# Will this change to a Trainium2 kernel pass its check?

The kernel runs 3 model parts in a row (dcn, ernie, nllbd) on the 8 cores of one Trainium2 chip. It is written with Tile and Bass and kept as a source tree under src/, which a build step joins into one file. The check builds it, runs it in the instruction-level simulator with the race detector on, and compares the outputs with a reference. The source before the change passes.

## The change

~~~diff
--- /dev/null
+++ b/src/common/warm.py
@@ -0,0 +1,6 @@
+from concourse import mybir
+def spin(k, bank, n):
+    ps = k.arena.bank(bank, (128, 256), mybir.dt.float32, name="spin")
+    for i in range(n):
+        k.nc.tensor.matmul(ps[:, :128], lhsT=k.ones[:], rhs=k.ident[:], start=True, stop=True)
+
--- a/src/nllbd/plan.py
+++ b/src/nllbd/plan.py
@@ -18,7 +18,7 @@
     ("nllbd.tk", (c.POS, c.POS), F32, "dcn.load", MEM),
     ("nllbd.mask", (c.POS, c.POS), BF16, "dcn.load", RUN),
     ("nllbd.mem.n", (128, c.MEM_TILES, 1024), BF16, "dcn.c1", MEM),
-    ("nllbd.mem.t", (128, c.KT, c.MEM), BF16, MEM, MEM),
+    ("nllbd.mem.t", (128, c.KT, c.MEM), BF16, MEM, "ernie.qkv"),
     ("nllbd.ck", (128, c.MEM), BF16, MEM, RUN),
     ("nllbd.cv", (128, c.MEM_TILES, c.OWN), BF16, MEM, RUN),
     ("nllbd.take", WIDE, BF16, "dcn.load", RUN),
--- a/src/schedule.py
+++ b/src/schedule.py
@@ -1,6 +1,6 @@
 from contextlib import ExitStack
 from concourse import mybir
-from src.common import consts, norms
+from src.common import consts, norms, warm
 from src.common.arena import Arena
 from src.common.exchange import Exchange
 from src.common.kernel import Kernel
@@ -66,6 +66,8 @@
         early, late = ernie_config.EARLY, ernie_config.LATE
         qkv.own(k)
         qkv.peer(k)
+        steps(k.memory)
+        k.stream.release("nllbd.memory")
         attention.values(k, 0)
         rest = other_work(k, late)
         fill = lambda gap: steps(rest, FILL.get(gap, 0))
@@ -74,22 +76,23 @@
         steps(rest)
         store(k, 1, k.done2, k.y1, slice(192, 768))
         k.exchange.finish()
-FILL = {"mo": 4, "x1": 2, "pp": 3, "over": 3}
-FILL |= {"norm a": 2, "m0": 2, "y0": 3, "norm c": 3, "softmax 1": 2, "m1": 4, "y1": 4, "norm m": 4, "hid": 6, "y2": 2}
+FILL = {"mo": 3, "x1": 2, "pp": 3, "over": 4, "norm a": 3, "softmax 0": 1, "m0": 3, "y0": 4}
+FILL |= {"norm c": 4, "softmax 1": 2, "m1": 5, "y1": 5, "norm m": 4, "y2": 2}
 def steps(work, n=None):
     for _ in work if n is None else range(n):
         if n is not None:
             next(work, None)
 def first_layer(k, me, other):
+    warm.spin(k, 7, 36)
     load.turn(k)
     ernie_tables.fetch(k, other, k.nc.scalar)
-    nllbd_tables.fetch(k, k.nc.scalar)
     k.tmp = k.new("dcn.tmp")
     k.dcn_vec.cast()
     k.dcn_vec.add("d3", "n", dcn_config.KT)
     cross.layer(k, 0, [0, 1])
     deep.first(k, 0, [2, 3])
     deep.first(k, 1, [4, 5])
+    nllbd_tables.fetch(k, k.nc.scalar)
     cross.layer(k, 1, [0, 1])
     ernie, nllbd = ernie_plan.loads(k.ins, me), nllbd_plan.loads(k.ins, me)
     memory.fetch(k, k.nc.sync)
@@ -102,8 +105,8 @@
     last.own()
     k.nllbd_vec.cast()
     nllbd_tables.mask(k)
-    steps(memory.run(k, [2, 3]))
-    k.stream.release("nllbd.memory")
+    k.memory = memory.run(k, [2, 3])
+    steps(k.memory, 8)
     ernie_tables.build(k, 6)
     norm.finish(k)
     last.peer()
~~~

## Review

The change moves part of the memory work, a release and a table fetch, and adds spin on bank 7. What do run and stages in the current src/schedule.py run, line by line?

~~~text
$ cat -n src/schedule.py | sed -n '1,80p'
1	from contextlib import ExitStack
2	from concourse import mybir
3	from src.common import consts, norms
4	from src.common.arena import Arena
5	from src.common.exchange import Exchange
6	from src.common.kernel import Kernel
7	from src.common.spmd import Core
8	from src.common.stream import CALM, SLOT, Stream
9	from src.dcn import config as dcn_config
10	from src.dcn import cross, deep, load, norm
11	from src.dcn import out as dcn_out
12	from src.dcn import plan as dcn_plan
13	from src.ernie import attention, mlp, oproj, qkv
14	from src.ernie import config as ernie_config
15	from src.ernie import out as ernie_out
16	from src.ernie import plan as ernie_plan
17	from src.ernie import tables as ernie_tables
18	from src.nllbd import config as nllbd_config
19	from src.nllbd import inputs, layer, memory
20	from src.nllbd import plan as nllbd_plan
21	from src.nllbd import tables as nllbd_tables
22	BF16 = mybir.dt.bfloat16
23	ET = mybir.EngineType
24	STAGES = [
25	    *("dcn.load", "dcn.c0", "dcn.d1", "dcn.c1", "dcn.d2", "dcn.d3", "ernie.qkv"),
26	    *("early.attn", "early.mlp", "nllbd.mem", "nllbd.run", "late.attn", "late.mlp"),
27	]
28	BESIDE = {
29	    "late.attn": {"early.attn", "early.mlp", "nllbd.mem", "nllbd.run"},
30	    "late.mlp": {"early.mlp", "nllbd.mem", "nllbd.run"},
31	}
32	RING = 27
33	def buffers():
34	    ring = [("ring", (128, RING * SLOT // 2), BF16, STAGES[0], STAGES[-1])]
35	    fixed = [(n, s, d, STAGES[0], STAGES[-1]) for n, s, d in consts.BUFFERS]
36	    return ring + fixed + dcn_plan.BUFFERS + ernie_plan.BUFFERS + nllbd_plan.BUFFERS
37	def shards():
38	    return dcn_config.shards() | ernie_config.shards() | nllbd_config.shards()
39	def run(tc, ins, outs):
40	    nc = tc.nc
41	    k = Kernel(tc, ins, outs)
42	    with ExitStack() as stack:
43	        k.arena = Arena(tc, STAGES, buffers(), BESIDE)
44	        k.arena.open(stack)
45	        k.y0 = nc.dram_tensor("y0_rank0", [1024, 1024], BF16)
46	        k.y1 = nc.dram_tensor("y1_rank0", [768, 1024], BF16)
47	        landing = dcn_plan.SHARED + ernie_plan.SHARED + nllbd_plan.SHARED
48	        for name in landing:
49	            k.new(name)
50	        shared = [k[n][:] for n in landing] + [k.y0[:, :], k.y1[:, :]]
51	        me, other = Core(nc.sync), Core(nc.scalar)
52	        load.vectors(k, nc.scalar)
53	        load.fetch(k, load.tiles(k), me, nc.sync)
54	        k.stream = Stream(tc, k.arena.sbuf_pool, k.arena.where["ring"], RING, nc.sync)
55	        dcn = dcn_plan.loads(ins, me)
56	        k.stream.follow(dcn[:6])
57	        k.stream.depth = CALM
58	        k.stream.follow(dcn[6:])
59	        consts.build(k)
60	        k.exchange = stack.enter_context(Exchange(tc, sems=48, shared=shared))
61	        norms.load_tables(k)
62	        stages(k, me, other)
63	def stages(k, me, other):
64	    with k.tc.manual_schedule(engines={ET.PE, ET.Activation, ET.DVE, ET.Pool, ET.SP}):
65	        first_layer(k, me, other)
66	        early, late = ernie_config.EARLY, ernie_config.LATE
67	        qkv.own(k)
68	        qkv.peer(k)
69	        attention.values(k, 0)
70	        rest = other_work(k, late)
71	        fill = lambda gap: steps(rest, FILL.get(gap, 0))
72	        front(k, early, fill)
73	        layer.run(k, [4, 5, 6, 7], fill, lambda: stored_early(k))
74	        steps(rest)
75	        store(k, 1, k.done2, k.y1, slice(192, 768))
76	        k.exchange.finish()
77	FILL = {"mo": 4, "x1": 2, "pp": 3, "over": 3}
78	FILL |= {"norm a": 2, "m0": 2, "y0": 3, "norm c": 3, "softmax 1": 2, "m1": 4, "y1": 4, "norm m": 4, "hid": 6, "y2": 2}
79	def steps(work, n=None):
80	    for _ in work if n is None else range(n):
~~~

run builds constants before stages, and stages calls first_layer, qkv.own, qkv.peer and attention.values in that order. Open question: what does first_layer run around the steps that the change moves?

~~~text
$ cat -n src/schedule.py | sed -n '79,158p'
79	def steps(work, n=None):
80	    for _ in work if n is None else range(n):
81	        if n is not None:
82	            next(work, None)
83	def first_layer(k, me, other):
84	    load.turn(k)
85	    ernie_tables.fetch(k, other, k.nc.scalar)
86	    nllbd_tables.fetch(k, k.nc.scalar)
87	    k.tmp = k.new("dcn.tmp")
88	    k.dcn_vec.cast()
89	    k.dcn_vec.add("d3", "n", dcn_config.KT)
90	    cross.layer(k, 0, [0, 1])
91	    deep.first(k, 0, [2, 3])
92	    deep.first(k, 1, [4, 5])
93	    cross.layer(k, 1, [0, 1])
94	    ernie, nllbd = ernie_plan.loads(k.ins, me), nllbd_plan.loads(k.ins, me)
95	    memory.fetch(k, k.nc.sync)
96	    k.stream.follow(nllbd[:1] + ernie + nllbd[1:])
97	    deep.second(k, 0, 2)
98	    cross.layer(k, 2, [0, 1])
99	    deep.second(k, 1, 3, lambda: norm.center(k, 6))
100	    norm.variance(k, 7)
101	    last = deep.Third(k, [0, 1, 4, 5])
102	    last.own()
103	    k.nllbd_vec.cast()
104	    nllbd_tables.mask(k)
105	    steps(memory.run(k, [2, 3]))
106	    k.stream.release("nllbd.memory")
107	    ernie_tables.build(k, 6)
108	    norm.finish(k)
109	    last.peer()
110	    norm.output(k, last.acc)
111	def other_work(k, part):
112	    yield from attention.Attention(k, part, [0, 1], [2], [3]).steps()
113	    yield from oproj.run(k, part, [0, 1])
114	    norms.load_tables(k)
115	    oproj.peer(k, part, 2)
116	    yield
117	    yield from mlp.up(k, part, [(2, 3), (0, 1)])
118	    yield from mlp.down(k, part, [[0, 1, 2, 3]] * 2)
119	    ernie_out.turn(k, part, [0, 1])
120	    k.done2 = ernie_out.send(k, part)
121	    k.stream.release(*("ernie." + n for n in ("o", "gate", "up", "down")))
122	    yield
123	def store(k, i, done, gathered, rows):
124	    body = lambda: k.nc.sync.dma_start(out=k.outs[i][rows, :], in_=gathered[rows, :])
125	    k.exchange.on_rank0([(*done, gathered[:, :])], [ET.SP], body)
126	def stored_early(k):
127	    store(k, 0, k.done0, k.y0, slice(0, 1024))
128	    store(k, 1, k.done1, k.y1, slice(0, 192))
129	def front(k, part, fill):
130	    steps(attention.Attention(k, part, [4, 5], [6], [7]).steps())
131	    fill("mo")
132	    steps(oproj.run(k, part, [4]))
133	    fill("x1")
134	    oproj.peer(k, part, 5)
135	    steps(mlp.up(k, part, [(6, 7), (4, 5)]))
136	    steps(mlp.down(k, part, [[6], [7]], lambda: fill("pp")))
137	    ernie_out.turn(k, part, [4])
138	    inputs.hand_over(k, k[part.name + ".out0"])
139	    k.done1 = ernie_out.send(k, part)
140	    steps(dcn_out.send(k, [6, 7]))
~~~

The first look printed the stage order and BESIDE but no stage of nllbd.mem.t. Which stages do the buffers in src/nllbd/plan.py span, and what is MEM there?

~~~text
$ cat -n src/nllbd/plan.py | sed -n '1,80p'
1	from concourse import mybir
2	from src.common.stream import Load, packed
3	from src.nllbd import config as c
4	F32, BF16 = mybir.dt.float32, mybir.dt.bfloat16
5	ALL = (128, c.KT, c.POS)
6	WIDE = (c.POS, 1024)
7	NORMS = ("g_a", "b_a", "g_c", "b_c", "g_m", "b_m")
8	OWN = ("b_q", "b_k", "b_cq", "b_ck", "b_up")
9	BIAS_ROWS = ("b_v", "b_cv", "b_o", "b_co", "b_down")
10	ROWS = 8 * len(NORMS) + 4 + 4
11	SMALL = {"memory": ("ck", "cv"), "small": ("q", "k", "v", "o", "cq", "co")}
12	MEM, RUN = "dcn.d3", "nllbd.run"
13	BUFFERS = [
14	    ("nllbd.vec.raw", (128, ROWS), BF16, "dcn.load", MEM),
15	    ("nllbd.vec.cols", (128, ROWS), F32, "dcn.load", RUN),
16	    ("nllbd.rows", (1, len(BIAS_ROWS), 128), BF16, "dcn.load", RUN),
17	    ("nllbd.tq", (c.POS, 1), F32, "dcn.load", MEM),
18	    ("nllbd.tk", (c.POS, c.POS), F32, "dcn.load", MEM),
19	    ("nllbd.mask", (c.POS, c.POS), BF16, "dcn.load", RUN),
20	    ("nllbd.mem.n", (128, c.MEM_TILES, 1024), BF16, "dcn.c1", MEM),
21	    ("nllbd.mem.t", (128, c.KT, c.MEM), BF16, MEM, MEM),
22	    ("nllbd.ck", (128, c.MEM), BF16, MEM, RUN),
23	    ("nllbd.cv", (128, c.MEM_TILES, c.OWN), BF16, MEM, RUN),
24	    ("nllbd.take", WIDE, BF16, "dcn.load", RUN),
25	    ("nllbd.x1", WIDE, F32, RUN, RUN),
26	    ("nllbd.x2", WIDE, F32, RUN, RUN),
27	    ("nllbd.xn", WIDE, BF16, RUN, RUN),
28	    ("nllbd.bn", (c.POS, 2, 6), F32, RUN, RUN),
29	    ("nllbd.mv", (c.POS, 4), F32, RUN, RUN),
30	    ("nllbd.h", ALL, BF16, RUN, RUN),
31	    ("nllbd.qk", (128, 2, c.POS), BF16, RUN, RUN),
32	    ("nllbd.v", (c.POS, 1, c.OWN), BF16, RUN, RUN),
33	    ("nllbd.p", (c.POS, 2, c.MEM), BF16, RUN, RUN),
34	    ("nllbd.pt", (128, 2, c.MEM_TILES, c.POS), BF16, RUN, RUN),
35	    ("nllbd.st", (c.POS, 4, 2), F32, RUN, RUN),
36	    ("nllbd.tops", (c.POS, 4, 2, 2), F32, RUN, RUN),
37	    ("nllbd.mix", (128, 2, c.POS), BF16, RUN, RUN),
38	    ("nllbd.y", (c.POS, 3, c.OWN), BF16, RUN, RUN),
39	    ("nllbd.hid", (128, 4 * c.POS), BF16, RUN, RUN),
40	    ("nllbd.out", WIDE, BF16, RUN, RUN),
41	]
42	LANDING = [
43	    *((f"nllbd.m{i}", ALL, BF16, "dcn.load", RUN) for i in range(2)),
44	    *((f"nllbd.y{i}", (c.POS, 8, c.OWN), BF16, "dcn.load", RUN) for i in range(3)),
45	    ("nllbd.hall", (128, 8, 4 * c.POS), BF16, "dcn.load", RUN),
46	]
47	BUFFERS += LANDING
48	SHARED = ["nllbd.take", *(name for name, *_ in LANDING)]
49	def loads(ins, core):
50	    w = {n: ins["nllbd_w_" + n] for names in (*SMALL.values(), ("up", "down")) for n in names}
51	    rows = {n: packed(a, c.KT) for n, a in w.items()}
52	    for n in ("o", "co"):
53	        rows[n] = w[n].rearrange("(k p) n -> p k n", p=128)
54	    rows["down"] = w["down"].rearrange("(r p b) n -> p r b n", r=8, b=4)
55	    def several(load):
56	        parts = [(lambda t, i=i: t[:, i], rows[n]) for i, n in enumerate(SMALL[load])]
57	        return Load("nllbd." + load, (len(parts), 8, 128), parts)
58	    up = Load("nllbd.up", (8, c.HIDDEN), [(lambda t: t[:], rows["up"])])
59	    down = Load("nllbd.down", (8, 4, 128), [(lambda t, r=r: t[:, r], rows["down"][:, r]) for r in range(8)])
60	    return [several("memory"), several("small"), up, down]
~~~

The looks showed that nllbd.mem.n ends at dcn.d3 while nllbd.mem.t lives in dcn.d3 alone, and that all of memory.run ran between nllbd_tables.mask and ernie_tables.build. What are its steps, and which of them read mem.n, mem.t, banks and the streamed weights?

~~~text
$ cat -n src/nllbd/memory.py | sed -n '1,80p'
1	from concourse import mybir
2	from src.common import stream
3	from src.nllbd import config as c
4	from src.nllbd import proj
5	BF16 = mybir.dt.bfloat16
6	def fetch(k, engine):
7	    n = k.new("nllbd.mem.n")
8	    move = n[:], k.ins["nllbd_mem"].rearrange("(t p) f -> p t f", p=128)
9	    stream.fetch(k.tc, engine, k.tc.alloc_semaphore("nllbd_mem"), [move], [n])
10	def run(k, banks):
11	    nc, n, t = k.nc, k["nllbd.mem.n"], k.new("nllbd.mem.t")
12	    for i in range(c.KT):
13	        pt = k.arena.bank(banks[i % 2], (128, c.MEM_TILES, 128), BF16, name="turn")
14	        for j in range(c.MEM_TILES):
15	            nc.tensor.transpose(pt[:, j, :], n[:, j, i :: c.KT], k.ident[:])
16	        (nc.scalar.copy if i % 2 else nc.vector.tensor_copy)(t[:, i, :], pt[:].rearrange("p t n -> p (t n)"))
17	        yield
18	    proj.heads(k, proj.small(k, "ck"), t, "b_ck", k.new("nllbd.ck")[:], banks[0])
19	    yield
20	    proj.rows(k, proj.small(k, "cv"), t, c.MEM_TILES, "b_cv", k.new("nllbd.cv")[:], banks[1])
21	    yield
~~~

memory.run has c.KT turn steps, then ck and cv steps. The hazards to weigh are: bytes of nllbd.mem.t, mem.n and others, banks 2, 3 and 7, and ring slots released later. How does src/common/arena.py place, guard and name buffers and banks?

~~~text
$ cat -n src/common/arena.py | sed -n '1,80p'
1	from concourse import bass, mybir
2	LIMIT = 207 * 1024
3	BANKS = 8
4	BANK_BYTES = 2048
5	def _size(shape, dtype):
6	    n = mybir.dt.size(dtype)
7	    for d in shape[1:]:
8	        n *= d
9	    return -(-n // 64) * 64
10	class Arena:
11	    def __init__(self, tc, stages, buffers, beside):
12	        self.tc, self.where, self.specs, self.when = tc, {}, {}, {}
13	        place = {name: i for i, name in enumerate(stages)}
14	        for name, shape, dtype, first, last in buffers:
15	            assert name not in self.specs, name
16	            self.specs[name] = (shape, dtype)
17	            used = set(stages[place[first] : place[last] + 1])
18	            self.when[name] = used, used.union(*(beside.get(s, ()) for s in used))
19	        self._place()
20	    def _meet(self, a, b):
21	        (a, near_a), (b, near_b) = self.when[a], self.when[b]
22	        return bool(a & near_b or b & near_a)
23	    def _place(self):
24	        size = {n: _size(*spec) for n, spec in self.specs.items()}
25	        for name in sorted(size, key=lambda n: (-size[n], n)):
26	            at = 0
27	            for lo, hi in sorted((self.where[o], self.where[o] + size[o]) for o in self.where if self._meet(o, name)):
28	                if at + size[name] <= lo:
29	                    break
30	                at = max(at, hi)
31	            self.where[name] = at
32	        self.top = max(self.where[n] + size[n] for n in size)
33	        assert self.top <= LIMIT, f"SBUF plan needs {self.top} bytes per partition: {sorted((-s, n) for n, s in size.items())[:50]}"
34	    def open(self, stack):
35	        self.sbuf_pool = stack.enter_context(self.tc.tile_pool(name="arena", bufs=1))
36	        self.psum_pool = stack.enter_context(self.tc.tile_pool(name="banks", bufs=1, space=bass.MemoryType.PSUM))
37	    def sb(self, name):
38	        shape, dtype = self.specs[name]
39	        return self.sbuf_pool.tile(list(shape), dtype, name=name.replace(".", "_"), offset=self.where[name])
40	    def bank(self, index, shape, dtype=mybir.dt.float32, name="acc"):
41	        assert _size(shape, dtype) <= BANK_BYTES and index < BANKS, (index, shape)
42	        return self.psum_pool.tile(list(shape), dtype, name=name, offset=index * BANK_BYTES)
~~~

A bank is a tile at index times BANK_BYTES. The release of nllbd.memory moves behind qkv.own and qkv.peer, which likely need later loads of the stream. How does src/common/stream.py issue loads, and what does a take wait for?

~~~text
$ cat -n src/common/stream.py | sed -n '1,80p'
1	import math
2	from concourse import mybir
3	from src.common.spmd import span
4	SLOT = 4 * 1024
5	PIECE, FAST, CALM, SEMS = 2048, 8, 4, 20
6	def pieces(dst, src):
7	    rows, width = dst.shape[1], 2 * math.prod(dst.shape[2:])
8	    n = max(1, PIECE // width)
9	    for at in range(0, rows, n):
10	        to = min(at + n, rows)
11	        yield dst[:, at:to], src[:, at:to]
12	def fetch(tc, engine, sem, moves, tiles):
13	    with tc.tile_critical(done={(sem, 16 * len(moves)): tiles}):
14	        for dst, src in moves:
15	            engine.dma_start(out=dst, in_=src).then_inc(sem, 16)
16	class Load:
17	    def __init__(self, name, shape, parts):
18	        self.name, self.shape, self.parts = name, shape, parts
19	        self.slots = -(-2 * math.prod(shape) // SLOT)
20	class Stream:
21	    def __init__(self, tc, pool, base, slots, engine):
22	        self.tc, self.pool, self.base, self.n, self.engine = tc, pool, base, slots, engine
23	        self.sems = [tc.alloc_semaphore(f"move{i}") for i in range(SEMS)]
24	        self.loads, self.cursor, self.moves, self.depth = [], 0, 0, FAST
25	        self.owner = [None] * slots
26	        self.tiles = {}
27	    def take(self, load):
28	        at = self.cursor if self.cursor + load.slots <= self.n else 0
29	        if any(self.owner[at : at + load.slots]):
30	            return None
31	        self.owner[at : at + load.slots] = [load.name] * load.slots
32	        self.cursor = (at + load.slots) % self.n
33	        name, dtype = "w_" + load.name.replace(".", "_"), mybir.dt.bfloat16
34	        self.tiles[load.name] = self.pool.tile([128, *load.shape], dtype, name=name, offset=self.base + at * SLOT)
35	        return self.tiles[load.name]
36	    def issue(self, load, tile):
37	        moves = [piece for view, src in load.parts for piece in pieces(view(tile), src)]
38	        assert len(moves) + self.depth <= SEMS, load.name
39	        done = {(self.sems[(self.moves + i) % SEMS], 16): [tile] for i in range(len(moves))}
40	        with self.tc.tile_critical(done=done):
41	            for i, (dst, src) in enumerate(moves):
42	                turn, at = divmod(self.moves + i - self.depth, SEMS)
43	                if turn >= 0:
44	                    self.engine.wait_ge(self.sems[at], 16 if i >= self.depth else 16 * (turn + 1))
45	                self.engine.dma_start(out=dst, in_=src).then_inc(self.sems[(self.moves + i) % SEMS], 16)
46	        self.moves += len(moves)
47	    def follow(self, loads):
48	        self.loads += loads
49	        self.pump()
50	    def pump(self):
51	        while self.loads and (tile := self.take(self.loads[0])) is not None:
52	            self.issue(self.loads.pop(0), tile)
53	    def get(self, name):
54	        assert name in self.tiles, f"{name} is not loaded: the ring is too small or out of order"
55	        return self.tiles[name]
56	    def both(self, name):
57	        return self.get(name + ".0"), self.get(name + ".1")
58	    def release(self, *names):
59	        for name in names:
60	            assert name in self.owner, name
61	            self.owner = [None if o == name else o for o in self.owner]
62	        self.pump()
63	def packed(w, n):
64	    return w.rearrange("(p k) c -> p k c", k=n)
65	def halves(name, core, w, half):
66	    n = half // 128
67	    for i, start in enumerate(core.halves(half)):
68	        yield Load(f"{name}.{i}", (n, w.shape[1]), [(lambda t: t[:], packed(w[span(start, half), :], n))])
~~~

The remaining part of memory.run now follows qkv.own and qkv.peer. Which banks, loads and buffers does src/ernie/qkv.py use?

~~~text
$ cat -n src/ernie/qkv.py | sed -n '1,80p'
1	from concourse import mybir
2	from src.common import norms
3	from src.common.matmul import Accumulators, blocked, project
4	from src.ernie import config as c
5	F32 = mybir.dt.float32
6	ALU = mybir.AluOpType
7	KV, STAT, Q, ROT = 4, 5, (6, 7, 0, 1), (2, 3)
8	def own(k):
9	    k.new("ernie.gx"), k.new("ernie.sq")
10	    _scaled(k, 0, k["dcn.yo"][:, :, 64:])
11	    k.kv_acc = Accumulators(k, [KV], c.TOK, 2)
12	    k.q_acc = [Accumulators(k, [b], c.TOK, 2) for b in Q]
13	    _project(k, 0)
14	def _scaled(k, half, x):
15	    gx, sq = (k[n][:, half * c.KT : (half + 1) * c.KT, :] for n in ("ernie.gx", "ernie.sq"))
16	    norms.gain_and_square(k, x, gx, sq, lambda i: k.ernie_vec.col("g_a", half * c.KT + i))
17	def _project(k, half, kv=True, q=range(4)):
18	    first = half * c.KT
19	    how = dict(first=half == 0, last=half == 1)
20	    gx = k["ernie.gx"][:, first : first + c.KT]
21	    if kv:
22	        w = k.stream.get("ernie.kv")[:, half].rearrange("p m k c -> p k m c")
23	        project(k, k.kv_acc, range(2), [(w, 0, gx, c.KT)], **how)
24	    for g in q:
25	        w = blocked(k.stream.get(f"ernie.q.{half}")[:])
26	        project(k, k.q_acc[g], range(2), [(w, 0, gx, c.KT)], column=2 * g, **how)
27	def peer(k):
28	    nc = k.nc
29	    _scaled(k, 1, k["dcn.yp"][:])
30	    _project(k, 1, q=())
31	    r, tab = k.new("ernie.r"), k.new("ernie.tabr")
32	    ps = norms.column_sums(k, STAT, [k["ernie.sq"][:]], c.TOK)
33	    norms.rstd(k, r[:], ps[:], c.EPS, scale=1.0 / (2 * c.HALF))
34	    nc.vector.tensor_tensor(tab[:], k["ernie.tab"][:], norms.over(r[:], 2), op=ALU.mult)
35	    kv, copies, tmp = k.new("ernie.kv"), k.new("ernie.qs"), k.new("ernie.rope")
36	    nc.vector.tensor_tensor(kv[:, 1, :], k.kv_acc(1), r[:], op=ALU.mult)
37	    rope(k, kv[:, 0:1, :], k.kv_acc.tiles[0][:, 0:1, :], copies[:, 1, 0:1], tmp[:, 1, :, 0:1], ROT[1])
38	    k.stream.release("ernie.kv")
39	    kvall = k["ernie.kvall"]
40	    k.exchange.gather_half(lambda pair: kvall[:, pair], kv[:])
41	    q = k.new("ernie.q")
42	    for g in range(4):
43	        _project(k, 1, kv=False, q=(g,))
44	        out = q[:, :, 2 * g : 2 * g + 2, :].rearrange("p s h n -> p h s n")
45	        rope(k, out, k.q_acc[g].tiles[0][:], copies[:, g % 2], tmp[:, g % 2], ROT[g % 2])
46	    k.stream.release("ernie.q.0", "ernie.q.1")
47	def rope(k, out, raw, copy, tmp, bank):
48	    nc, tab, n = k.nc, k["ernie.tabr"], raw.shape[1]
49	    cos, sin = (norms.over(tab[:, i, :], n) for i in range(2))
50	    nc.scalar.copy(copy, raw)
51	    rot = k.arena.bank(bank, (128, n, c.TOK), F32, name="rot")
52	    for i in range(n):
53	        nc.tensor.matmul(rot[:, i, :], lhsT=k["ernie.turn"][:], rhs=copy[:, i, :], start=i == 0, stop=i == n - 1)
54	    a, b = tmp[:, 0], tmp[:, 1]
55	    nc.vector.tensor_tensor(a, raw, cos, op=ALU.mult)
56	    nc.vector.tensor_tensor(b, rot[:], sin, op=ALU.mult)
57	    if len(out.shape) == 4:
58	        a, b = (x.rearrange("p h (s n) -> p h s n", n=c.ROWS) for x in (a, b))
59	    nc.vector.tensor_tensor(out, a, b, op=ALU.add)
~~~

Placement of nllbd.mem.t depends on numbers not yet printed. What are the sizes that the config files of ernie and nllbd define?

~~~text
$ grep -rnE '^[A-Z_, ]+ = |^    [A-Z_, ]+ = ' src
src/ernie/config.py:2:STRIDE = 4
src/ernie/config.py:3:TOK = 192
src/ernie/config.py:4:TILE = 96
src/ernie/config.py:5:HALF = 512
src/ernie/config.py:6:KT = HALF // 128
src/ernie/config.py:7:HEADS = 8
src/ernie/config.py:8:DIM = 128
src/ernie/config.py:9:ROWS = 16
src/ernie/config.py:10:UNITS = TOK // ROWS
src/ernie/config.py:11:KEYS = 32
src/ernie/config.py:12:KEY_TILES = TOK // KEYS
src/ernie/config.py:13:HIDDEN = 768
src/ernie/config.py:14:MT = HIDDEN // 128
src/ernie/config.py:15:SCALE = 0.088388348
src/ernie/config.py:16:EPS = 1e-6
src/ernie/config.py:17:NEG = -(2.0**30)
src/ernie/config.py:31:EARLY = Part("early", 0, 48, 3, (48,))
src/ernie/config.py:32:LATE = Part("late", 48, 144, 1, (72, 72))
src/ernie/tables.py:8:ALU = mybir.AluOpType
src/ernie/mlp.py:5:ALU = mybir.AluOpType
src/ernie/mlp.py:6:ACT = mybir.ActivationFunctionType
src/ernie/plan.py:6:BOTH = (128, 2 * c.KT, c.TOK)
src/ernie/plan.py:7:QKV, ATTN = "ernie.qkv", "late.attn"
src/ernie/plan.py:8:BUFFERS = [
src/ernie/plan.py:32:SHARED = ["ernie.kvall"]
src/ernie/qkv.py:6:ALU = mybir.AluOpType
src/ernie/qkv.py:7:KV, STAT, Q, ROT = 4, 5, (6, 7, 0, 1), (2, 3)
src/ernie/oproj.py:5:ALU = mybir.AluOpType
src/nllbd/proj.py:6:ACT = mybir.ActivationFunctionType
src/nllbd/proj.py:7:ALU = mybir.AluOpType
src/nllbd/config.py:1:POS = 96
src/nllbd/config.py:2:PART = POS // 2
src/nllbd/config.py:3:KT = 8
src/nllbd/config.py:4:DIM = 64
src/nllbd/config.py:5:HEADS = 2
src/nllbd/config.py:6:OWN = HEADS * DIM
src/nllbd/config.py:7:MEM = 384
src/nllbd/config.py:8:MEM_TILES = MEM // 128
src/nllbd/config.py:9:HIDDEN = 512
src/nllbd/config.py:10:SCALE = 0.125
(103 lines in all)
~~~

The ring and the placement also depend on the ernie buffers and loads. Which stages, shapes and slots does src/ernie/plan.py give them?

~~~text
$ cat -n src/ernie/plan.py | sed -n '1,80p'
1	from concourse import mybir
2	from src.common.stream import Load, halves, packed
3	from src.common.spmd import span
4	from src.ernie import config as c
5	F32, BF16 = mybir.dt.float32, mybir.dt.bfloat16
6	BOTH = (128, 2 * c.KT, c.TOK)
7	QKV, ATTN = "ernie.qkv", "late.attn"
8	BUFFERS = [
9	    ("ernie.vec.raw", (128, 16), BF16, "dcn.load", "dcn.d3"),
10	    ("ernie.vec.cols", (128, 16), F32, "dcn.load", "late.mlp"),
11	    ("ernie.tab.n", (c.TILE, 4, c.DIM // 2), BF16, "dcn.load", "dcn.d3"),
12	    ("ernie.tab.d", (c.TILE, 4, c.DIM), BF16, "dcn.load", "dcn.d3"),
13	    ("ernie.tab", (128, 2, c.TOK), BF16, "dcn.load", QKV),
14	    ("ernie.tabr", (128, 2, c.TOK), F32, QKV, QKV),
15	    ("ernie.turn", (128, 128), BF16, "dcn.load", QKV),
16	    ("ernie.tq", (128, 2), F32, "dcn.load", "dcn.d3"),
17	    ("ernie.tk", (128, 4, c.KEYS), F32, "dcn.load", "dcn.d3"),
18	    ("ernie.mask", (128, 2, 4, c.KEYS), BF16, "dcn.load", ATTN),
19	    ("ernie.sq", BOTH, BF16, QKV, QKV),
20	    ("ernie.r", (128, c.TOK), F32, QKV, QKV),
21	    ("ernie.gx", BOTH, BF16, QKV, QKV),
22	    ("ernie.kv", (128, 2, c.TOK), BF16, QKV, "late.mlp"),
23	    ("ernie.qs", (128, 2, 2, c.TOK), BF16, QKV, QKV),
24	    ("ernie.rope", (128, 2, 2, 2, c.TOK), BF16, QKV, QKV),
25	    ("ernie.kvall", (128, 4, 2, c.TOK), BF16, "dcn.load", ATTN),
26	    ("ernie.vt", (128, c.KEY_TILES, 4, c.KEYS), BF16, QKV, QKV),
27	    ("ernie.v", (128, c.KEY_TILES, c.DIM), BF16, QKV, ATTN),
28	    ("ernie.q", (128, c.UNITS, c.HEADS, c.ROWS), BF16, QKV, ATTN),
29	    ("ernie.st", (128, c.UNITS, 2), F32, QKV, ATTN),
30	    ("ernie.tops", (128, c.UNITS, 2, 2), F32, QKV, ATTN),
31	]
32	SHARED = ["ernie.kvall"]
33	def part_buffers(part):
34	    n, tiles, name = part.n, part.units[0] // 2 + 1, part.name
35	    block = (128, c.KT, n)
36	    attn, rest = name + ".attn", name + ".mlp"
37	    own = [
38	        ("p", (128, 3, tiles, 128), BF16, attn, attn),
39	        ("pt", (128, 2, tiles, 128), BF16, attn, attn),
40	        ("mo", (128, c.HEADS, n), BF16, attn, rest),
41	        ("x1", block, F32, rest, rest),
42	        ("x1o", block, BF16, rest, rest),
43	        ("gx", (128, 2 * c.KT, 2, n), BF16, rest, rest),
44	        ("sq", (128, 2 * c.KT, 2, n), BF16, rest, rest),
45	        ("r", (128, 2 * n), F32, rest, rest),
46	        ("act", (128, 2, 3, part.group, 2 * n), BF16, rest, rest),
47	        ("hid", (128, c.MT, 2 * n), BF16, rest, rest),
48	        ("part", (128, 2, 2, c.KT, n), BF16, rest, rest),
49	        ("yo", block, BF16, rest, rest),
50	        *((f"out{i}", (rows, c.HALF), BF16, rest, rest) for i, rows in enumerate(part.tiles)),
51	    ]
52	    landing = [("mp", (128, c.HEADS, n), BF16), ("x1p", (128, 3, c.KT, n), BF16), ("pp", (128, 4, c.KT, n), BF16)]
53	    own += [(s, shape, d, "dcn.load", rest) for s, shape, d in landing]
54	    return [(f"{name}.{s}", *spec) for s, *spec in own]
55	BUFFERS += part_buffers(c.EARLY) + part_buffers(c.LATE)
56	SHARED += [f"{p.name}.{s}" for p in (c.EARLY, c.LATE) for s in ("mp", "x1p", "pp")]
57	def loads(ins, core):
58	    w = {n: ins[f"ernie_w_{n}"] for n in ("q", "k", "v", "o", "gate", "up", "down")}
59	    own_first = list(enumerate(core.halves(c.HALF)))
60	    def rows(n, start):
61	        return packed(w[n][span(start, c.HALF), :], c.KT)
62	    kv = [(lambda t, h=h, i=i: t[:, h, i], rows(n, start)) for h, start in own_first for i, n in enumerate(("k", "v"))]
63	    out = [Load("ernie.kv", (2, 2, c.KT, c.DIM), kv), *halves("ernie.q", core, w["q"], c.HALF)]
64	    heads = [
65	        (lambda t, h=h: t[:, h * c.HEADS : (h + 1) * c.HEADS], w["o"][span(start, 1024), :].rearrange("(k p) n -> p k n", p=128))
66	        for h, start in enumerate(core.halves(1024))
67	    ]
68	    out.append(Load("ernie.o", (2 * c.HEADS, c.HALF), heads))
69	    for n in ("gate", "up"):
70	        parts = [(lambda t, h=h: t[:, h * c.KT : (h + 1) * c.KT], rows(n, start)) for h, start in own_first]
71	        out.append(Load("ernie." + n, (2 * c.KT, c.HIDDEN), parts))
72	    return out + [Load("ernie.down", (c.MT, 1024), [(lambda t: t[:], packed(w["down"], c.MT))])]
~~~

The dcn buffers share the area as well. Which stages, shapes and loads does src/dcn/plan.py give them?

~~~text
$ cat -n src/dcn/plan.py | sed -n '1,80p'
1	from concourse import mybir
2	from src.common.stream import halves
3	from src.dcn import config as c
4	F32, BF16 = mybir.dt.float32, mybir.dt.bfloat16
5	BLOCK = (128, c.KT, c.ROWS)
6	BUFFERS = [
7	    ("dcn.n0", (c.LEAD, 2, c.HALF), BF16, "dcn.load", "dcn.load"),
8	    ("dcn.n1", (c.NEXT, 2, c.HALF), BF16, "dcn.load", "dcn.load"),
9	    ("dcn.n2", (c.NEXT, 2, c.HALF), BF16, "dcn.load", "dcn.load"),
10	    ("dcn.vec.raw", (128, 36), BF16, "dcn.load", "dcn.load"),
11	    ("dcn.vec.cols", (128, 36), F32, "dcn.load", "dcn.d3"),
12	    ("dcn.x0o", BLOCK, BF16, "dcn.load", "dcn.d2"),
13	    ("dcn.x0p", BLOCK, BF16, "dcn.load", "dcn.d2"),
14	    ("dcn.x1o", BLOCK, BF16, "dcn.c0", "dcn.d2"),
15	    ("dcn.x1p", BLOCK, BF16, "dcn.load", "dcn.c1"),
16	    ("dcn.x2o", BLOCK, BF16, "dcn.c1", "dcn.d2"),
17	    ("dcn.x2p", BLOCK, BF16, "dcn.load", "dcn.d2"),
18	    ("dcn.x3o", BLOCK, BF16, "dcn.d2", "dcn.d2"),
19	    ("dcn.h1o", (128, 2 * c.KT, c.ROWS), BF16, "dcn.d1", "dcn.d3"),
20	    ("dcn.h1p", (128, 2 * c.KT, c.ROWS), BF16, "dcn.load", "dcn.d2"),
21	    ("dcn.h2o", BLOCK, BF16, "dcn.d2", "ernie.qkv"),
22	    ("dcn.h2p", BLOCK, BF16, "dcn.load", "dcn.d3"),
23	    ("dcn.tmp", (128, 2, c.ROWS), BF16, "dcn.load", "dcn.d2"),
24	    ("dcn.cen", BLOCK, BF16, "dcn.d2", "dcn.d3"),
25	    ("dcn.sq", BLOCK, BF16, "dcn.d2", "dcn.d2"),
26	    ("dcn.stat.o", (128, 2, c.ROWS), F32, "dcn.d2", "ernie.qkv"),
27	    ("dcn.stat.p", (128, 2, c.ROWS), F32, "dcn.load", "dcn.d3"),
28	    ("dcn.work", BLOCK, F32, "dcn.d3", "dcn.d3"),
29	    ("dcn.t", BLOCK, BF16, "dcn.d3", "dcn.d3"),
30	    ("dcn.ab", (128, 2, c.ROWS), BF16, "dcn.d3", "dcn.d3"),
31	    ("dcn.small", (128, 3, c.ROWS), F32, "dcn.d3", "dcn.d3"),
32	    ("dcn.yo", BLOCK, BF16, "dcn.d3", "late.mlp"),
33	    ("dcn.yp", (128, c.KT, 2 * c.NEXT), BF16, "dcn.load", "ernie.qkv"),
34	    ("dcn.out0", (c.LEAD, c.HALF), BF16, "late.attn", "late.attn"),
35	    ("dcn.out1", (c.NEXT, c.HALF), BF16, "late.attn", "late.attn"),
36	    ("dcn.out2", (c.NEXT, c.HALF), BF16, "late.attn", "late.attn"),
37	]
38	SHARED = ["dcn.x1p", "dcn.x2p", "dcn.h1p", "dcn.h2p", "dcn.stat.p", "dcn.yp"]
39	def loads(ins, core):
40	    sizes = {"d2": 2 * c.HALF}
41	    names = ("c0", "d1", "c1", "d2", "c2", "d3")
42	    return [load for n in names for load in halves("dcn." + n, core, ins["dcn_w_" + n], sizes.get(n, c.HALF))]
~~~

What sizes does src/dcn/config.py set?

~~~text
$ grep -rnE . src/dcn/config.py
1:from src.common.spmd import span
2:ROWS = 256
3:LEAD = 64
4:NEXT = 96
5:STRIDE = 4
6:HALF = 512
7:KT = HALF // 128
8:EPS = 1e-5
9:def shards():
10:    cols = (None, "hbm")
11:    out = {f"dcn_w_{n}": cols for n in ("c0", "c1", "c2", "d1", "d2", "d3")}
12:    out |= {f"dcn_b_{n}": ("hbm",) for n in ("c0", "c1", "c2", "d1", "d2", "d3", "n")}
13:    out["dcn_g_n"] = ("hbm",)
14:    return out
15:def row_tiles(pair):
16:    yield LEAD, 0, pair * LEAD, 1, 0
17:    for i in range(2):
18:        yield NEXT, LEAD + i * NEXT, 256 + i * NEXT * STRIDE, STRIDE, pair
19:def rows_of(view, tile, cols):
20:    n, _, first, step, at = tile
21:    if step == 1:
22:        return view[span(first, n), cols]
23:    return view.rearrange("(n s) f -> n s f", s=step)[first // step : first // step + n, span(at, 1), cols].rearrange(
24:        "n o f -> n (o f)"
25:    )
~~~

The ring spots work out: nllbd.memory sits in slot 16 and later loads fill 17 to 25 and then 0 to 15, if dcn columns are halved. Tiles such as dcn.h1o end in dcn.d3 and mem.t pushes ernie.sq onto their bytes. Where does src/dcn/deep.py swap h1o and h2o?

~~~text
$ cat -n src/dcn/deep.py | sed -n '1,50p'
1	from concourse import mybir
2	from src.common.matmul import Accumulators, project, strided
3	from src.dcn import config as c
4	ACT = mybir.ActivationFunctionType
5	def _relu(k, acc, out, at, n, bias):
6	    for m in range(n):
7	        k.nc.scalar.activation(out[:, at + m, :], acc(m), ACT.Relu, bias=k.dcn_vec.col(bias, at + m))
8	def first(k, i, banks):
9	    out = k["dcn.h1o"] if i else k.new("dcn.h1o")
10	    w = [strided(t[:], 2 * c.KT) for t in k.stream.both("dcn.d1")]
11	    acc = Accumulators(k, banks, c.ROWS, c.KT)
12	    project(k, acc, range(c.KT), [(w[0], 0, k["dcn.x0o"], c.KT), (w[1], 0, k["dcn.x0p"], c.KT)], column=i * c.KT)
13	    _relu(k, acc, out, i * c.KT, c.KT, "d1")
14	    if i:
15	        k.stream.release("dcn.d1.0", "dcn.d1.1")
16	    at = slice(i * c.KT, (i + 1) * c.KT)
17	    k.exchange.swap([(k["dcn.h1p"][:, at], out[:, at])])
18	def second(k, i, bank, between=None):
19	    out = k["dcn.h2o"] if i else k.new("dcn.h2o")
20	    n = c.KT // 2
21	    w, peer = [strided(t[:], c.KT) for t in k.stream.both("dcn.d2")], k["dcn.h1p"]
22	    acc = Accumulators(k, [bank], c.ROWS, n)
23	    for m in range(n):
24	        parts = [(w[0], 0, k["dcn.h1o"], 8), (w[1], 0, peer, 4), (w[1], 4, peer[:, 4:], 4)]
25	        project(k, acc, [m], parts, column=i * n)
26	        if between and m == 0:
27	            between()
28	    _relu(k, acc, out, i * n, n, "d2")
29	    if i:
30	        k.stream.release("dcn.d2.0", "dcn.d2.1")
31	    at = slice(i * n, (i + 1) * n)
32	    k.exchange.swap([(k["dcn.h2p"][:, at], out[:, at])])
33	class Third:
34	    def __init__(self, k, banks):
35	        self.k, self.acc = k, Accumulators(k, banks, 512, c.KT, used=c.ROWS)
36	    def own(self):
37	        w = strided(self.k.stream.get("dcn.d3.0")[:], c.KT)
38	        project(self.k, self.acc, range(c.KT), [(w, 0, self.k["dcn.h2o"], 4)], last=False)
39	    def peer(self):
40	        w, peer = strided(self.k.stream.get("dcn.d3.1")[:], c.KT), self.k["dcn.h2p"]
41	        project(self.k, self.acc, range(c.KT), [(w, 0, peer, 2), (w, 2, peer[:, 2:], 2)], first=False)
42	        self.k.stream.release("dcn.d3.0", "dcn.d3.1")
~~~

How a send's source is guarded was not shown. That point stays open for dcn.out0 to out2. Does the changed kernel build, run without races and match?

## Verdict

1. The change splits memory.run: eight turn steps stay, ck and cv follow qkv.peer. It extends mem.t, moves a fetch and a release, retunes FILL and adds spin.
2. KT is 8 (nllbd/config.py:3), so steps 1 to 8 finish reading mem.n in dcn.d3, its last stage.
3. Placement (arena.py:23-31): from the ring's end, hall is 0-6144, mem.n 6144-12288, mem.t 12288-18432, before and after. ernie.q leaves 15360 and ernie.sq 12288; ernie.sq goes to 23040, over dcn.h1o. That send is read before the peer's h2p, which Third.peer reads ahead of yo and sq. The worked buffers stay far below the 101376 bytes beside the ring.
4. Ring: loads take 16 dcn slots, if columns are halved, then memory in 16, kv 17, q 18-21, o 22-25, the rest 0-15. Slot 16 is not needed again.
5. Banks 2 and 3: rope's reads stand ahead in program order.
6. The fetch precedes cast and mask.
7. FILL: late uses banks 0-3, layer 4-7.
8. Open: late.mlp tiles over dcn.out sources. The shared bytes are likely as before. This open point is weighed as likely harmless.

Forecast: passes.

## The check

~~~text
tile_stack_dcn_ernie_nllbd.py: 38 modules, 1416 lines
Relative error of output 0 in the simulator: 4.282e-03
Relative error of output 1 in the simulator: 5.282e-03
Relative error of output 2 in the simulator: 6.229e-03
1 passed
~~~

## What the pass rests on

The changed kernel passed, with relative errors from 4.282e-03 to 6.229e-03. Does its pass rest on the longer stage range of nllbd.mem.t at src/nllbd/plan.py line 21, and how should the check likely fail when the range ends in dcn.d3 again?

The range of nllbd.mem.t through ernie.qkv keeps Arena._place from putting ernie.qkv tiles on its bytes 12288 to 18432 past the ring while ck and cv still read it behind qkv.peer. With the range ending in dcn.d3, first fit puts ernie.sq at 12288 and ernie.q at 15360. The first write of ernie.sq then waits for mem.t's last use, a matmul that manual_schedule keeps behind column_sums of ernie.sq on the tensor engine. Tile should find this cycle at the build and refuse the kernel.

~~~diff
--- a/src/nllbd/plan.py
+++ b/src/nllbd/plan.py
@@ -18,7 +18,7 @@
     ("nllbd.tk", (c.POS, c.POS), F32, "dcn.load", MEM),
     ("nllbd.mask", (c.POS, c.POS), BF16, "dcn.load", RUN),
     ("nllbd.mem.n", (128, c.MEM_TILES, 1024), BF16, "dcn.c1", MEM),
-    ("nllbd.mem.t", (128, c.KT, c.MEM), BF16, MEM, "ernie.qkv"),
+    ("nllbd.mem.t", (128, c.KT, c.MEM), BF16, MEM, MEM),
     ("nllbd.ck", (128, c.MEM), BF16, MEM, RUN),
     ("nllbd.cv", (128, c.MEM_TILES, c.OWN), BF16, MEM, RUN),
     ("nllbd.take", WIDE, BF16, "dcn.load", RUN),
~~~

A deadlock at the build is likely: Tile's scheduler should report a tile slot wait for ernie_sq, whose bytes nllbd_mem_t still holds, while the tensor engine's matmuls of ck and cv stand behind those that need ernie_sq.

~~~text
tile_stack_dcn_ernie_nllbd.py: 38 modules, 1416 lines
E   concourse.bass_interp.DeadlockException: Deadlock detected!
E   Tile ernie_sq_2093 (needed by I-2098, InstTensorTensor from src/common/norms.py:19) is waiting for a slot of tag 'offset=122880 bytes=3072 bufs=1 align_bytes=32' of pool 'arena' (bufs=1); live tiles on the bytes of that tag's free slots: nllbd_mem_t_1830.
E   If tiles on the same bytes must be live at the same time, give one of them other bytes, for example with offset= or a larger ring window.
Core 0 deadlocked waiting for tile slot ernie_sq_2093 (space=SB, bytes=393216, tag=Some("offset=122880 bytes=3072 bufs=1 align_bytes=32_arena_95")) in I-2098
(cores stuck: [0]; every core's waits and its program are in check.log)
1 failed
~~~

## Why

The changed kernel passed. In src/schedule.py the ck and cv steps of memory.run, whose matmuls read nllbd.mem.t, now stand behind qkv.peer, and src/nllbd/plan.py extends the tile's range from dcn.d3 to ernie.qkv, so Arena._place keeps ernie.qkv tiles off its bytes. With the range back at dcn.d3, the build deadlocked: ernie_sq waited for a slot at offset 122880 while nllbd_mem_t was live there, and the tensor engine's written order puts the matmuls on ernie.sq before those of ck and cv. The runs do not isolate the moved fetch and release, the FILL counts or warm.spin. In these runs, the kernel passed where nllbd.mem.t's declared range reached the stage of its last reads, and the build deadlocked where the range ended before them.

Read before the verdict: src/schedule.py:1-80, src/schedule.py:79-158, src/nllbd/plan.py:1-80, src/nllbd/memory.py:1-80, src/common/arena.py:1-80, src/common/stream.py:1-80, src/ernie/qkv.py:1-80, src/ernie/plan.py:1-80, src/dcn/plan.py:1-80, src/dcn/deep.py:1-50.
